# Will this change to a Trainium2 kernel pass its check?

The kernel runs 3 model parts in a row (electra, cnx2, lstm) on the 8 cores of one Trainium2 chip. It is written with Tile and Bass and kept as a source tree under src/, which a build step joins into one file. The check builds it, runs it in the instruction-level simulator with the race detector on, and compares the outputs with a reference. The source before the change passes.

## The change

~~~diff
--- a/src/cnx2/conv.py
+++ b/src/cnx2/conv.py
@@ -27,6 +27,7 @@
     copied = [(act, act(nc.scalar.activation(half("c_u", 0), us[0], Act.Copy)))]
     pe.hold(nc.vector, conved[1])
     copied.append((dve, dve(nc.vector.tensor_copy(out=half("c_u", 1), in_=us[1]))))
+    spin(env, s, (1, 0), 1)
     total = s.take((2, 1))[:, PAD:PAD + OWN]
     for h in range(2):
         copied[h][0].hold(nc.tensor, copied[h][1])
--- a/src/cnx2/layer.py
+++ b/src/cnx2/layer.py
@@ -1,7 +1,6 @@
 from src.cnx2 import conv, ffn, finish, prepare, response
 from src.common.exchange import Mail
 from src.common.pe import spin
-from src.electra import leave
 def run(env, s, loads):
     h_mail, a_mail, y_mail = ([Mail(env, f"c_{n}{h}", renew=h == 1) for h in range(2)] for n in "hay")
     z_mail = Mail(env, "c_z", renew=True)
@@ -18,18 +17,15 @@
         if b == 0:
             prepare.diagonals(env, s, 1, 2, 5)
         load(h_mail[1])
-        spin(env, s, (1, 0), (13, 16)[b])
-        if b == 1:
-            s.need(env.nc.gpsimd, "c_hall1")
-            leave.share(env, s)
+        spin(env, s, (1, 0), (13, 20)[b])
         ffn.up(env, s, b)
         response.share(env, s, b, z_mail)
         ffn.down(env, s, b, 0, a_mail, {1: lambda: response.weigh(env, s)})
         ffn.down(env, s, b, 1, y_mail, {})
         finish.add(env, s)
         response.factor(env, s)
+        load(y_mail[1])
         if b == 0:
-            load(y_mail[1])
             prepare.diagonals(env, s, 1, 5, 7)
         spin(env, s, (2, 0), 4)
         finish.add_weighed(env, s, b == 1)
--- a/src/electra/ffn.py
+++ b/src/electra/ffn.py
@@ -1,7 +1,7 @@
 from concourse import mybir
 from concourse.alu_op_type import AluOpType as Op
 from src.common import tables
-from src.common.pe import transpose
+from src.common.pe import spin, transpose
 from src.electra.config import D, KEEP
 from src.electra.rows import normalize
 Act = mybir.ActivationFunctionType
@@ -17,6 +17,7 @@
         ps = s.take(bank)[:, 0:KEEP]
         dve.hold(nc.tensor, marks[k])
         m = pe(transpose(env, ps, a["e_nx"][:, 128 * k:128 * k + 128], ident[0:KEEP, 0:KEEP]))
+        spin(env, s, (2, 0), 1 if k < 3 else 3)
         if k % 2:
             pe.hold(nc.scalar, m)
             evac.append((act, act(nc.scalar.activation(a["e_nT"][:, k, :], ps, Act.Identity, bias=col[:, 4 + k:5 + k], scale=col[:, k:k + 1]))))
--- a/src/electra/leave.py
+++ b/src/electra/leave.py
@@ -1,7 +1,7 @@
 from concourse import mybir
 from concourse.alu_op_type import AluOpType as Op
 from src.common.exchange import Mail
-from src.common.pe import transpose
+from src.common.pe import spin, transpose
 from src.electra.config import A_ROWS, B_ROWS, HALO, KEEP, WIN
 Act = mybir.ActivationFunctionType
 def turn(env, s, marks):
@@ -11,6 +11,7 @@
         ps = s.take(bank)[:, 0:WIN]
         dve.hold(nc.tensor, marks[k])
         m = pe(transpose(env, ps, a["e_nx"][0:WIN, 128 * k:128 * k + 128], ident[0:WIN, 0:WIN]))
+        spin(env, s, (2, 0), 1 if k < 3 else 5)
         if k % 2:
             pe.hold(nc.scalar, m)
             s.give(bank, act, act(nc.scalar.activation(xb[:, k, :], ps, Act.Identity, bias=col[:, 12 + k:13 + k], scale=col[:, 8 + k:9 + k])))
--- a/src/lstm/layer.py
+++ b/src/lstm/layer.py
@@ -2,6 +2,7 @@
 from src.common import tables
 from src.common.exchange import Mail
 from src.common.pe import spin
+from src.electra import leave
 from src.lstm import prepare, rows
 from src.lstm.config import GROUP, SLOTS, STEPS
 from src.lstm.post import Post
@@ -61,6 +62,8 @@
         rec.bias(i + 1)
         rec.gates_x(i + 1, range(0, 8))
     rec.share(i)
+    if i == 3:
+        leave.share(env, s)
     for name in names:
         if name.split(".")[1] in SENDS and not name.endswith("share_out"):
             stage(posts, name)
--- a/src/schedule.py
+++ b/src/schedule.py
@@ -27,12 +27,11 @@
         thin = lambda queue, a, b: lloads.w_back(env, queue)[a:b]
         w0, w1 = (cloads.weights(env, b) for b in range(2))
         electra.run(env, s, cloads.small(env, 0),
-                    lambda: w0[0:1] + thin("sp", 0, 18) + w0[1:] + lloads.initial(env),
+                    lambda: w0 + thin("sp", 0, 18) + lloads.initial(env),
                     lambda i: ((lloads.state(env), cloads.small(env, 1)), (thin("pool", 18, 32),))[i])
         w_in, mlp = lloads.w_in(env), lloads.mlp(env)
         wo, up, md = mlp[0:8], mlp[8:12], mlp[12:15]
-        pauses = [w1[0:1] + w_in[0:3], w1[1:] + w_in[3:6], w_in[6:8], lloads.mlp_small(env) + wo[0:2] + up[0:1], wo[2:4] + up[1:2],
-                  wo[4:6] + up[2:3], wo[6:8] + up[3:4], md[0:1], [], md[1:2], md[2:3]]
+        pauses = [w1[0:1], w1[1:] + w_in[0:6], w_in[6:8], up + lloads.mlp_small(env), wo[0:4], wo[4:8], md[0:1], [], md[1:2], [], md[2:3]]
         cnx2.run(env, s, pauses)
         posts = lstm.run(env, s, pauses)
         banks = [b[:] for b in env.arena.banks]
~~~

## Review

The diff adds calls of spin in src/cnx2/conv.py, src/electra/ffn.py and src/electra/leave.py and moves leave.share into src/lstm/layer.py. Where are spin, leave.share and the pauses list defined and called, and with which banks is spin called?

~~~text
$ grep -rnE 'spin\(|import.*spin|leave\.|def share|def transpose|pauses|def load\b|load\(' src
src/electra/layer.py:2:from src.common.pe import spin
src/electra/layer.py:14:    spin(env, s, (2, 0), 8)
src/electra/layer.py:16:    spin(env, s, (2, 0), 6)
src/electra/layer.py:23:    spin(env, s, (2, 0), 8)
src/electra/layer.py:24:    leave.turn(env, s, marks)
src/electra/leave.py:29:def share(env, s):
src/cnx2/layer.py:3:from src.common.pe import spin
src/cnx2/layer.py:8:    def load(mail):
src/cnx2/layer.py:20:        load(h_mail[1])
src/cnx2/layer.py:21:        spin(env, s, (1, 0), (13, 16)[b])
src/cnx2/layer.py:24:            leave.share(env, s)
src/cnx2/layer.py:32:            load(y_mail[1])
src/cnx2/layer.py:34:        spin(env, s, (2, 0), 4)
src/cnx2/response.py:6:def share(env, s, b, mail):
src/cnx2/conv.py:5:from src.common.pe import spin
src/cnx2/conv.py:36:    spin(env, s, (1, 0), 2)
src/cnx2/conv.py:65:def share(env, s, mails):
src/schedule.py:34:        pauses = [w1[0:1] + w_in[0:3], w1[1:] + w_in[3:6], w_in[6:8], lloads.mlp_small(env) + wo[0:2] + up[0:1], wo[2:4] + up[1:2],
src/schedule.py:36:        cnx2.run(env, s, pauses)
src/schedule.py:37:        posts = lstm.run(env, s, pauses)
src/schedule.py:41:    leave.store(env)
src/common/pe.py:4:def spin(env, s, bank, n):
src/common/pe.py:8:def transpose(env, out, src, ident):
src/lstm/recur.py:50:    def share(self, i):
src/lstm/layer.py:4:from src.common.pe import spin
src/lstm/layer.py:70:        spin(env, s, (3, 1), 5)
src/lstm/layer.py:75:        spin(env, s, (3, 1), 2)
src/lstm/post.py:60:    def share_x(self):
src/lstm/post.py:148:    def share_parts(self):
src/lstm/post.py:170:    def share_out(self):
src/build.py:76:        return load(module).resolve(there, f"{path_of(self.name)}:{line}")
src/build.py:88:            home, new = load(self.modules[n.value.id]).resolve(n.attr, at)
src/build.py:158:def load(name):
src/build.py:164:            load(m)
src/build.py:169:    load("src.main")
~~~

The grep printed the definition of spin at src/common/pe.py:4, leave.share at src/electra/leave.py:29 and the spin calls with banks (1, 0), (2, 0) and (3, 1). How does spin take and give its bank, and would it wait for a bank that is still held?

~~~text
$ cat -n src/common/pe.py | sed -n '1,40p'
1	def zero(env, bank):
2	    a = env.arena
3	    return env.nc.tensor.matmul(bank, lhsT=a["ones"][:], rhs=a["zeros"][:], start=True, stop=True)
4	def spin(env, s, bank, n):
5	    ps = s.take(bank)
6	    for _ in range(n):
7	        zero(env, ps)
8	def transpose(env, out, src, ident):
9	    return env.nc.tensor.matmul(out, lhsT=src, rhs=ident, start=True, stop=True)
~~~

Lines 4 to 7 of src/common/pe.py show that spin calls s.take on its bank and writes the bank with n start=True matmuls, and gives nothing back; whether take waits was not shown. Where are take, give, need and hold defined, and who uses banks by take?

~~~text
$ grep -rnE 'def (take|give|need|hold|mark|wait)|\.take\(|\.give\(|banks' src
src/electra/rows.py:26:        s.give((0, h), dve, m)
src/electra/rows.py:38:        ps = s.take((0, half))[0:KEEP, 0:HALF]
src/electra/leave.py:11:        ps = s.take(bank)[:, 0:WIN]
src/electra/leave.py:16:            s.give(bank, act, act(nc.scalar.activation(xb[:, k, :], ps, Act.Identity, bias=col[:, 12 + k:13 + k], scale=col[:, 8 + k:9 + k])))
src/electra/leave.py:19:            s.give(bank, dve, dve(nc.vector.tensor_scalar(out=xb[:, k, :], in0=ps, scalar1=col[:, 8 + k:9 + k], scalar2=col[:, 12 + k:13 + k], op0=Op.mult, op1=Op.add)))
src/electra/ffn.py:17:        ps = s.take(bank)[:, 0:KEEP]
src/electra/ffn.py:26:        s.give(bank, *evac[k])
src/electra/ffn.py:34:        bank = s.take(BANKS[g])
src/electra/ffn.py:45:        s.give(BANKS[g], act, done[g])
src/electra/ffn.py:56:        ps = s.take((0, half))[0:KEEP, 0:HALF]
src/electra/attend.py:20:            ps = s.take((n % 2, i))
src/electra/attend.py:25:        peaked[n] = dve(nc.vector.tensor_reduce(out=a["e_max"][:, n:n + 1], in_=a.banks[n % 2][:, :, 0:320], axis=mybir.AxisListType.XY, op=Op.max, negate=True))
src/electra/attend.py:30:        expd[n] = act(nc.scalar.activation(a["e_p"][:, n % 2, :].rearrange("p (i c) -> p i c", i=2), a.banks[n % 2][:, :, 0:320], Act.Exp,
src/electra/attend.py:33:            s.give((n % 2, i), act, expd[n])
src/electra/attend.py:41:        ps = s.take(bank)
src/electra/attend.py:50:        s.give(bank, act, copied[n])
src/electra/attend.py:53:        mx = s.take(bank)[0:64, 0:128]
src/electra/attend.py:61:        s.give(bank, dve, kept[n])
src/electra/qkv.py:14:        ps = s.take(bank)
src/electra/qkv.py:25:        s.give(bank, *copied[t])
src/electra/qkv.py:29:        qk, v = a.banks[2][:, t // 4, 128 * (t % 4):128 * (t % 4) + 128], a.banks[3][:, 0, 64 * t:64 * t + 64]
src/electra/qkv.py:38:        m = dve(nc.vector.tensor_scalar(out=a["e_qT"][:, cols], in0=a.banks[2][0:64, i, 0:width], scalar1=a["e_bqk32"][0:64, :], scalar2=0.125, op0=Op.add, op1=Op.mult))
src/electra/qkv.py:40:        s.give((2, i), act, act(nc.scalar.activation(a["e_kT"][:, cols], a.banks[2][64:128, i, 0:width], Act.Identity, bias=a["e_bqk32"][64:128, :])))
src/electra/qkv.py:57:    m = dve(nc.vector.tensor_copy(out=a["e_v"][:], in_=a.banks[3][:, 0, 0:320].rearrange("p (t e) -> p t e", t=TILES)))
src/electra/qkv.py:58:    s.give((3, 0), dve, m)
src/cnx2/response.py:26:    bank, den = s.take((0, 0))[:, PAD:PAD + 24], a["c_den"]
src/cnx2/response.py:33:    s.give((0, 0), dve, m)
src/cnx2/conv.py:13:        ps = s.take((0, h))[:, PAD:PAD + HALF]
src/cnx2/conv.py:24:    us = [a.banks[0][:, h, PAD:PAD + HALF].rearrange("p (k t) -> p k t", k=HK) for h in range(2)]
src/cnx2/conv.py:30:    total = s.take((2, 1))[:, PAD:PAD + OWN]
src/cnx2/conv.py:39:    s.give((2, 1), dve, m)
src/cnx2/conv.py:41:    squares = s.take((2, 0))[:, PAD:PAD + OWN]
src/cnx2/conv.py:45:        s.give((0, h), dve, m)
src/cnx2/conv.py:54:    s.give((2, 0), act, m)
src/cnx2/finish.py:19:    a, ps = env.arena, s.take(bank)[:, PAD:PAD + PART]
src/cnx2/finish.py:31:        s.give((2, h), dve, m)
src/cnx2/finish.py:42:            s.give((3, h), dve, marks[h])
src/cnx2/finish.py:51:        s.give((3, h), dve, m)
src/cnx2/ffn.py:13:        zero(env, s.take((k // 2, k % 2)))
src/cnx2/ffn.py:14:    ps = [s.take(bank)[:, PAD:PAD + POS] for bank in UP]
(84 lines in all)
~~~

The grep cut off before the definitions of take and give, which it did not show. src/common holds pe.py, and src/build.py joins modules; the effect of the diff's spins depends on how s.take waits. Does src/common/lines.py, a likely home because s carries lines of engine marks, hold take and give?

~~~text
$ cat -n src/common/lines.py | sed -n '1,75p'
1	from contextlib import contextmanager
2	class Line:
3	    def __init__(self, tc, name, step=1, fresh=False):
4	        self.sem, self.step, self.n, self.name = tc.alloc_semaphore(name, fresh=fresh), step, 0, name
5	    def __call__(self, inst):
6	        inst.then_inc(self.sem, self.step)
7	        self.n += self.step
8	        return self.n
9	    def hold(self, engine, mark):
10	        engine.wait_ge(self.sem, mark)
11	class Section:
12	    def __init__(self, env, done):
13	        self.env, self.done_at, self.board, self.credit = env, done, {}, {}
14	        self.pe, self.act, self.dve, self.pool = env.lines
15	    def done(self, line, mark, *names):
16	        whole = [self.env.arena[n][:] if isinstance(n, str) else self.env.arena.pair_of(n) for n in names]
17	        self.done_at.setdefault((line.sem, mark), []).extend(whole)
18	    def close_lines(self):
19	        for line in (*self.env.lines, *self.env.transfers):
20	            if line.n:
21	                self.done_at.setdefault((line.sem, line.n), [])
22	    def note(self, name, *marks):
23	        self.board[name] = marks
24	    def need(self, engine, *names):
25	        for name in names:
26	            for line, mark in self.board[name]:
27	                line.hold(engine, mark)
28	    def meet(self, *engines):
29	        for engine in engines:
30	            for line in self.env.lines:
31	                line.hold(engine, line.n)
32	    def give(self, bank, line, mark):
33	        self.credit[bank] = (line, mark)
34	    def take(self, bank):
35	        if bank in self.credit:
36	            line, mark = self.credit.pop(bank)
37	            line.hold(self.env.nc.tensor, mark)
38	        return self.env.arena.banks[bank[0]][:, bank[1], :]
39	@contextmanager
40	def section(env, name):
41	    done = {}
42	    with env.tc.tile_critical(name=name, done=done):
43	        sec = Section(env, done)
44	        yield sec
45	        sec.close_lines()
~~~

Lines 32 to 38 of src/common/lines.py show that take waits only if a credit exists for the bank, pops it, and otherwise returns the bank at once. So a spin on a bank whose reader has not given it yet would overwrite it. Which banks do the transposes in src/electra/ffn.py use, and is (2, 0) among them?

~~~text
$ cat -n src/electra/ffn.py | sed -n '1,75p'
1	from concourse import mybir
2	from concourse.alu_op_type import AluOpType as Op
3	from src.common import tables
4	from src.common.pe import transpose
5	from src.electra.config import D, KEEP
6	from src.electra.rows import normalize
7	Act = mybir.ActivationFunctionType
8	HALF = D // 2
9	GROUP = 4
10	BANKS = ((3, 0), (3, 1), (1, 0), (1, 1))
11	def up(env, s, marks, beside):
12	    nc, a, ident, col, pe, act, dve = env.nc, env.arena, env.arena["ident"], env.arena["col_a"], s.pe, s.act, s.dve
13	    evac = []
14	    s.need(nc.scalar, "col_a")
15	    for k in range(4):
16	        bank = (1 + k // 2, k % 2)
17	        ps = s.take(bank)[:, 0:KEEP]
18	        dve.hold(nc.tensor, marks[k])
19	        m = pe(transpose(env, ps, a["e_nx"][:, 128 * k:128 * k + 128], ident[0:KEEP, 0:KEEP]))
20	        if k % 2:
21	            pe.hold(nc.scalar, m)
22	            evac.append((act, act(nc.scalar.activation(a["e_nT"][:, k, :], ps, Act.Identity, bias=col[:, 4 + k:5 + k], scale=col[:, k:k + 1]))))
23	        else:
24	            pe.hold(nc.vector, m)
25	            evac.append((dve, dve(nc.vector.tensor_scalar(out=a["e_nT"][:, k, :], in0=ps, scalar1=col[:, k:k + 1], scalar2=col[:, 4 + k:5 + k], op0=Op.mult, op1=Op.add))))
26	        s.give(bank, *evac[k])
27	    tables.warm(env, s, Act.Gelu_apprx_tanh)
28	    beside()
29	    for line, m in evac:
30	        line.hold(nc.tensor, m)
31	    env.stream.hold(nc.tensor, "e_brow")
32	    done = []
33	    for g in range(4):
34	        bank = s.take(BANKS[g])
35	        env.stream.hold(nc.tensor, "e_wup", first=g + 1)
36	        for i in range(GROUP):
37	            m, ps = GROUP * g + i, bank[:, 128 * i:128 * i + KEEP]
38	            nc.tensor.matmul(ps, lhsT=a["e_brow"][:, 128 * m:128 * m + 128], rhs=a["ones"][:, 0:KEEP], start=True, stop=False)
39	            for k in range(4):
40	                mm = nc.tensor.matmul(ps, lhsT=a["e_wup"][:, k, 128 * m:128 * m + 128], rhs=a["e_nT"][:, k, :], start=False, stop=k == 3)
41	        mark = pe(mm)
42	        pe.hold(nc.scalar, mark)
43	        src = bank.rearrange("p (i c) -> p i c", i=GROUP)[:, :, 0:KEEP]
44	        done.append(act(nc.scalar.activation(a["e_hid"][:, GROUP * g:GROUP * g + GROUP, :], src, Act.Gelu_apprx_tanh)))
45	        s.give(BANKS[g], act, done[g])
46	    tables.warm(env, s, Act.Sqrt)
47	    s.done(pe, pe.n, "e_wup", "e_brow", "e_nT")
48	    s.done(act, act.n, "e_nT")
49	    s.done(dve, dve.n, "e_nT")
50	    return done
51	def down(env, s, hid):
52	    nc, a, vec, pe, pool = env.nc, env.arena, env.arena["e_vec"], s.pe, s.pool
53	    parts = []
54	    for half in range(2):
55	        env.stream.hold(nc.tensor, "e_wdown", first=half + 1)
56	        ps = s.take((0, half))[0:KEEP, 0:HALF]
57	        for k in range(16):
58	            if half == 0 and k % GROUP == 0:
59	                s.act.hold(nc.tensor, hid[k // GROUP])
60	            mm = nc.tensor.matmul(ps, lhsT=a["e_hid"][:, k, :], rhs=a["e_wdown"][:, k, HALF * half:HALF * half + HALF], start=k == 0, stop=k == 15)
61	        parts.append((ps, pe(mm)))
62	    s.note("e_weights_free", (pe, pe.n))
63	    marks = normalize(env, s, parts, "e_x1")
64	    s.dve.hold(nc.gpsimd, marks[-1])
65	    m = pool(nc.gpsimd.tensor_tensor(out=a["e_y0"][:], in0=a["e_nx"][:], in1=vec[:, 4, :], op=Op.mult))
66	    pool.hold(nc.gpsimd, m)
67	    s.note("e_y0", (pool, pool(nc.gpsimd.tensor_tensor(out=a["e_y0"][:], in0=a["e_y0"][:], in1=vec[:, 5, :], op=Op.add))))
68	    s.done(pe, pe.n, "e_hid", "e_wdown")
69	    s.done(s.act, s.act.n, "e_hid", "e_mv")
70	    s.done(s.dve, s.dve.n, "e_t", "e_stats", "e_mv", "e_nx")
71	    s.done(pool, pool.n, "e_vec", "e_bias", "e_x1", "e_nx", "e_y0")
72	    return marks
~~~

Yes: line 16 gives k = 2 bank (2, 0), and the new spin falls after the transpose and before the give on line 26, so take on it finds the credit popped. Hazards: this overwrite; the twin in leave.turn; leave.share without its need; pause list and stream order; the conv spin on (1, 0). What banks, needs and sends does src/electra/leave.py hold?

~~~text
$ cat -n src/electra/leave.py | sed -n '1,70p'
1	from concourse import mybir
2	from concourse.alu_op_type import AluOpType as Op
3	from src.common.exchange import Mail
4	from src.common.pe import transpose
5	from src.electra.config import A_ROWS, B_ROWS, HALO, KEEP, WIN
6	Act = mybir.ActivationFunctionType
7	def turn(env, s, marks):
8	    nc, a, ident, col, pe, act, dve, xb = env.nc, env.arena, env.arena["ident"], env.arena["col_a"], s.pe, s.act, s.dve, env.arena["c_xb"]
9	    for k in range(4):
10	        bank = (1 + k // 2, k % 2)
11	        ps = s.take(bank)[:, 0:WIN]
12	        dve.hold(nc.tensor, marks[k])
13	        m = pe(transpose(env, ps, a["e_nx"][0:WIN, 128 * k:128 * k + 128], ident[0:WIN, 0:WIN]))
14	        if k % 2:
15	            pe.hold(nc.scalar, m)
16	            s.give(bank, act, act(nc.scalar.activation(xb[:, k, :], ps, Act.Identity, bias=col[:, 12 + k:13 + k], scale=col[:, 8 + k:9 + k])))
17	        else:
18	            pe.hold(nc.vector, m)
19	            s.give(bank, dve, dve(nc.vector.tensor_scalar(out=xb[:, k, :], in0=ps, scalar1=col[:, 8 + k:9 + k], scalar2=col[:, 12 + k:13 + k], op0=Op.mult, op1=Op.add)))
20	    act.hold(nc.vector, act.n)
21	    dve.hold(nc.vector, dve.n)
22	    s.need(nc.vector, "edge")
23	    for i, edge in enumerate((slice(0, HALO), slice(WIN - HALO, WIN))):
24	        dve(nc.vector.tensor_scalar(out=xb[:, 0:4, edge], in0=xb[:, 0:4, edge], scalar1=a["edge"][:, i:i + 1], scalar2=None, op0=Op.mult))
25	    s.note("c_xb", (dve, dve.n))
26	    s.done(pe, pe.n, "e_nx")
27	    s.done(act, act.n, "col_a")
28	    s.done(dve, dve.n, "col_a")
29	def share(env, s):
30	    a, mail = env.arena, Mail(env, "e_y0")
31	    s.need(env.nc.gpsimd, "e_y0")
32	    mail.send(env, a["e_y0all"][:], a["e_y0"][:], "repeat", "R p f -> S p R f")
33	    mail.close(s, ["e_y0all"], ["e_y0"])
34	def store(env):
35	    nc, a, y = env.nc, env.arena, env.outs[0]
36	    al = a["e_y0all"]
37	    nc.sync.dma_start(out=y[256:640, :].rearrange("(r p) d -> p r d", p=B_ROWS), in_=al[HALO:HALO + B_ROWS, :, :])
38	    nc.sync.dma_start(out=y[0:256, :].rearrange("(r p) d -> p r d", p=A_ROWS), in_=al[WIN:KEEP, :, :])
~~~

Line 10 of src/electra/leave.py uses the same banks, so its k = 2 spin at (2, 0) also precedes the give on line 19. Line 31 needs the board entry e_y0, and line 32 sends e_y0 to e_y0all. In src/schedule.py, where the diff reorders queues: do electra, cnx2 and lstm share one section, and which stream calls precede them?

~~~text
$ cat -n src/schedule.py | sed -n '1,50p'
1	from src.cnx2 import layer as cnx2
2	from src.cnx2 import loads as cloads
3	from src.common import columns, constants, exchange
4	from src.common.lines import section
5	from src.common.map import place
6	from src.electra import layer as electra
7	from src.electra import leave
8	from src.electra import loads as eloads
9	from src.lstm import layer as lstm
10	from src.lstm import loads as lloads
11	from src.lstm import rows as lrows
12	def start(env, s):
13	    nc, groups = env.nc, env.stream.issue_groups
14	    x, small = eloads.first(env)
15	    env.stream.issue(s, x)
16	    env.read_core_index("sp")
17	    groups(s, nc.scalar, small[0:2], small[2:3], small[3:])
18	    constants.build(env, s, 3072)
19	    exchange.hello(env, s)
20	    env.read_core_index("pool")
21	    groups(s, nc.gpsimd, eloads.residual(env), eloads.rows(env), columns.loads(env, "e_stage", eloads.vectors(env)))
22	def run(env):
23	    place(env.arena)
24	    constants.identity(env)
25	    with section(env, "main") as s:
26	        start(env, s)
27	        thin = lambda queue, a, b: lloads.w_back(env, queue)[a:b]
28	        w0, w1 = (cloads.weights(env, b) for b in range(2))
29	        electra.run(env, s, cloads.small(env, 0),
30	                    lambda: w0[0:1] + thin("sp", 0, 18) + w0[1:] + lloads.initial(env),
31	                    lambda i: ((lloads.state(env), cloads.small(env, 1)), (thin("pool", 18, 32),))[i])
32	        w_in, mlp = lloads.w_in(env), lloads.mlp(env)
33	        wo, up, md = mlp[0:8], mlp[8:12], mlp[12:15]
34	        pauses = [w1[0:1] + w_in[0:3], w1[1:] + w_in[3:6], w_in[6:8], lloads.mlp_small(env) + wo[0:2] + up[0:1], wo[2:4] + up[1:2],
35	                  wo[4:6] + up[2:3], wo[6:8] + up[3:4], md[0:1], [], md[1:2], md[2:3]]
36	        cnx2.run(env, s, pauses)
37	        posts = lstm.run(env, s, pauses)
38	        banks = [b[:] for b in env.arena.banks]
39	        for line in (s.pe, s.act, s.dve):
40	            s.done(line, line.n, *banks)
41	    leave.store(env)
42	    lrows.store(env)
43	    for p in posts:
44	        p.store()
~~~

The output of src/electra/leave.py leaves open whether the entry e_y0, noted at src/electra/ffn.py line 67, is on the board of the section that src/lstm/layer.py uses. In src/lstm/layer.py, where the diff puts leave.share after rec.share(i): which section is s there, how are pauses consumed, and what precedes the send?

~~~text
$ cat -n src/lstm/layer.py | sed -n '1,80p'
1	from concourse import mybir
2	from src.common import tables
3	from src.common.exchange import Mail
4	from src.common.pe import spin
5	from src.lstm import prepare, rows
6	from src.lstm.config import GROUP, SLOTS, STEPS
7	from src.lstm.post import Post
8	from src.lstm.recur import Recurrence
9	Act = mybir.ActivationFunctionType
10	PLAN = {
11	    4: ["0.project"], 5: ["0.share_x"], 6: ["0.stats", "0.turn"], 7: ["0.up01"], 8: ["0.up2", "1.project"], 9: ["1.share_x", "0.down"],
12	    10: ["0.share_parts", "1.stats", "1.turn"], 11: ["0.total", "0.share_out", "1.up01"],
13	}
14	STORES = {8: "e_y0all", 9: "l_y1r"}
15	TAIL = ["2.project", "2.share_x", "1.up2", "1.down", "2.stats", "x 1.share_parts", "2.turn", "2.up", "2.down",
16	        "2.share_parts", "1.total", "1.share_out", "2.total", "2.share_out"]
17	SENDS = ("share_x", "share_parts", "share_out")
18	def run(env, s, loads):
19	    mails = {n: Mail(env, f"l_{n}") for n in ("x", "p0", "p1", "o0", "o1", "o2")}
20	    posts, rec = [Post(env, s, g, mails["x"], mails[f"p{g % 2}"], mails[f"o{g}"]) for g in range(3)], Recurrence(env, s)
21	    tables.warm(env, s, Act.Sigmoid)
22	    rows.gather(env, s)
23	    for i in range(STEPS):
24	        step(env, s, rec, posts, i)
25	        if loads:
26	            env.stream.issue(s, loads.pop(0), gate=(rec.mails[i % 2].sent, rec.mails[i % 2].sent.n))
27	        if i in STORES:
28	            s.done(rec.mails[i % 2].sent, rec.mails[i % 2].sent.n, STORES[i])
29	    assert not loads
30	    rec.close()
31	    rec.mails[(STEPS - 1) % 2].arrived.hold(env.nc.vector, rec.arrived[STEPS])
32	    posts[2].keep(STEPS - 1)
33	    tables.warm(env, s, Act.Sqrt)
34	    for name in TAIL:
35	        if name.startswith("x "):
36	            s.need(env.nc.gpsimd, "xall2")
37	        stage(posts, name.removeprefix("x "))
38	    return posts
39	def stage(posts, name):
40	    g, what = name.split(".")
41	    getattr(posts[int(g)], what)()
42	def step(env, s, rec, posts, i):
43	    nc, names = env.nc, PLAN.get(i, [])
44	    if i == 0:
45	        env.stream.hold(nc.tensor, "l_bin", "l_win", "l_wback")
46	        s.need(nc.tensor, "part", "l_start")
47	        rec.bias(0)
48	        rec.gates_h(0, stop=False)
49	        s.need(nc.tensor, "y1t_first0")
50	        rec.gates_x(0, (0, 1, 2, 6, 7, 8))
51	        s.need(nc.tensor, "y1t_first1")
52	        rec.ready = s.pe(rec.gates_x(0, (3, 4, 5, 9, 10, 11), stop=True))
53	        s.need(nc.tensor, "y1t")
54	    else:
55	        rec.gates_h(i)
56	        for e in (nc.vector, nc.gpsimd):
57	            rec.mails[(i - 1) % 2].arrived.hold(e, rec.arrived[i])
58	        posts[(i - 1) // GROUP].keep(i - 1)
59	    rec.cell(i)
60	    if i + 1 < STEPS:
61	        rec.bias(i + 1)
62	        rec.gates_x(i + 1, range(0, 8))
63	    rec.share(i)
64	    for name in names:
65	        if name.split(".")[1] in SENDS and not name.endswith("share_out"):
66	            stage(posts, name)
67	    if i + 1 < STEPS:
68	        rec.gates_x(i + 1, range(8, SLOTS))
69	    if i < 4:
70	        spin(env, s, (3, 1), 5)
71	    for name in names:
72	        if name.split(".")[1] not in SENDS or name.endswith("share_out"):
73	            stage(posts, name)
74	    if 4 < i < STEPS - 1:
75	        spin(env, s, (3, 1), 2)
76	    if i in (0, 1, 2):
77	        rows.turn(env, s, i)
78	    if i in (1, 2, 7):
79	        posts[{1: 0, 2: 1, 7: 2}[i]].residual()
80	    if i == 4:
~~~

Line 25 of src/schedule.py gives one section main to electra, cnx2 and lstm, so the e_y0 entry stays on its board, and src/lstm/layer.py lines 25 and 26 pop the rest of pauses. The send now comes later: where are e_y0, e_y0all and c_hall1 placed?

~~~text
$ grep -rnE 'e_y0|c_hall1|"edge"|place\(|def (send|close|done|issue|hold|pair_of)\b|l_wo\b|l_up\b|l_wup|l_wdown|l_md' src
src/electra/plan.py:24:KEPT = [("e_y0", (KEEP, D), BF16), ("e_y0all", (KEEP, HEADS, D), BF16)]
src/electra/leave.py:22:    s.need(nc.vector, "edge")
src/electra/leave.py:24:        dve(nc.vector.tensor_scalar(out=xb[:, 0:4, edge], in0=xb[:, 0:4, edge], scalar1=a["edge"][:, i:i + 1], scalar2=None, op0=Op.mult))
src/electra/leave.py:30:    a, mail = env.arena, Mail(env, "e_y0")
src/electra/leave.py:31:    s.need(env.nc.gpsimd, "e_y0")
src/electra/leave.py:32:    mail.send(env, a["e_y0all"][:], a["e_y0"][:], "repeat", "R p f -> S p R f")
src/electra/leave.py:33:    mail.close(s, ["e_y0all"], ["e_y0"])
src/electra/leave.py:36:    al = a["e_y0all"]
src/electra/ffn.py:65:    m = pool(nc.gpsimd.tensor_tensor(out=a["e_y0"][:], in0=a["e_nx"][:], in1=vec[:, 4, :], op=Op.mult))
src/electra/ffn.py:67:    s.note("e_y0", (pool, pool(nc.gpsimd.tensor_tensor(out=a["e_y0"][:], in0=a["e_y0"][:], in1=vec[:, 5, :], op=Op.add))))
src/electra/ffn.py:71:    s.done(pool, pool.n, "e_vec", "e_bias", "e_x1", "e_nx", "e_y0")
src/cnx2/layer.py:23:            s.need(env.nc.gpsimd, "c_hall1")
src/cnx2/plan.py:16:MAIL = [("c_hall0", (128, 8, HK * OWN), BF16), ("c_hall1", (128, 8, HK * OWN), BF16)]
src/cnx2/finish.py:15:    pool(nc.gpsimd.tensor_scalar(out=x[:, :, 0:HALO], in0=x[:, :, 0:HALO], scalar1=a["edge"][:, 0:1], scalar2=None, op0=Op.mult))
src/cnx2/finish.py:16:    s.note("c_x'", (pool, pool(nc.gpsimd.tensor_scalar(out=x[:, :, WIN - HALO:], in0=x[:, :, WIN - HALO:], scalar1=a["edge"][:, 1:2], scalar2=None, op0=Op.mult))))
src/cnx2/finish.py:17:    s.done(pool, pool.n, "c_x", "c_xb", f"c_lsb{b}", "edge")
src/cnx2/ffn.py:25:    s.need(nc.tensor, "c_hall1")
src/cnx2/ffn.py:37:    s.done(pe, pe.n, "c_hall0", "c_hall1", f"c_wup{b}")
src/schedule.py:23:    place(env.arena)
src/common/arena.py:26:    def pair_of(self, ap):
src/common/lines.py:9:    def hold(self, engine, mark):
src/common/lines.py:15:    def done(self, line, mark, *names):
src/common/stream.py:10:    def issue(self, s, loads, gate=None):
src/common/stream.py:30:    def hold(self, engine, *names, first=None):
src/common/constants.py:5:    ("half", (128, 4), F32), ("eps5", (128, 1), F32), ("eps6", (128, 1), F32), ("tiny", (128, 1), F32), ("edge", (128, 2), F32), ("edges", (128, 9), F32), ("warm", (1, 32), F32), ("hello", (1, 8), F32),
src/common/constants.py:25:    m = s.pool(env.nc.gpsimd.tensor_copy(out=env.arena["edge"][:], in_=env.arena["edges"][:, bass.ds(env.pid["pool"], 2)]))
src/common/constants.py:26:    s.note("edge", (s.pool, m))
src/common/constants.py:27:    s.done(s.pool, m, "edge", "edges")
src/common/exchange.py:13:    def send(self, env, dst, src, kind, pattern, **sizes):
src/common/exchange.py:20:    def close(self, s, dst, src):
src/common/map.py:6:def place(a):
src/lstm/recur.py:62:    def close(self):
src/lstm/layer.py:14:STORES = {8: "e_y0all", 9: "l_y1r"}
src/lstm/plan.py:4:MLP = [("l_wmup", (128, SLOTS, MID), BF16), ("l_wmdown", (128, 3, H), BF16), ("l_wo", (128, SLOTS, UNITS), BF16)]
src/lstm/post.py:38:        self.env.stream.hold(nc.tensor, "l_wo")
src/lstm/post.py:40:            mm = nc.tensor.matmul(ps, lhsT=a["l_tr"][:, c, :], rhs=a["l_wo"][:, weight_slot(c), :], start=c == 0, stop=c == SLOTS - 1)
src/lstm/post.py:58:        s.done(s.pe, m, "l_tr", "l_wo")
src/lstm/loads.py:26:    out = [Load("l_wo", a["l_wo"][r:128:8, :, :], wo[r]) for r in range(8)]
src/build.py:20:    return SRC.parent / (module.replace(".", "/") + ".py")
src/build.py:47:        self.prefix = "" if name == "src.main" else name.removeprefix("src.").replace(".", "_") + "__"
(44 lines in all)
~~~

The grep placed e_y0 and e_y0all in KEPT at src/electra/plan.py line 24, c_hall1 in MAIL at src/cnx2/plan.py line 16, and pointed to place at src/common/map.py line 6; addresses were not shown. In src/common/map.py, which tiles lie over KEPT and over the weights that the new pauses load earlier?

~~~text
$ cat -n src/common/map.py | sed -n '1,60p'
1	from src.cnx2 import plan as cnx2
2	from src.common import constants
3	from src.common.arena import TOTAL
4	from src.electra import plan as electra
5	from src.lstm import plan as lstm
6	def place(a):
7	    small = a.stack(0, constants.PLAN + cnx2.CONSTS + cnx2.SHARED + lstm.CONSTS)
8	    weights = a.stack(small, electra.WEIGHTS)
9	    assert a.stack(small, lstm.MLP + lstm.POST_ROWS) <= weights
10	    kept = a.stack(weights, electra.KEPT + cnx2.MAIL + cnx2.KEPT)
11	    state = a.stack(kept, lstm.STATE)
12	    bridge = a.stack(state, electra.CONSTS + electra.BRIDGE)
13	    work = max(a.stack(bridge, electra.FRONT), a.stack(bridge, electra.BACK), a.stack(state, cnx2.WORK))
14	    cweights = a.stack(work, cnx2.WEIGHTS)
15	    assert a.stack(work, lstm.POST) <= cweights
16	    end = a.stack(cweights, lstm.RECUR + lstm.STORED)
17	    assert end <= TOTAL
~~~

Apart from placement in src/common/map.py, the order of loads is open, because pauses now takes one list more in src/cnx2/layer.py than before. In src/common/stream.py, to which the grep pointed at lines 10 and 30, how do issue and hold order the queue, and does a gate block the engine?

~~~text
$ cat -n src/common/stream.py | sed -n '1,50p'
1	RING = 16
2	LOADED = 16
3	class Load:
4	    def __init__(self, name, dst, src):
5	        self.name, self.dst, self.src = name, dst, src
6	class Stream:
7	    def __init__(self, env):
8	        self.env, self.at, self.own, self.here = env, 0, 0, {}
9	        self.ring = [env.tc.alloc_semaphore(f"load{i}") for i in range(RING)]
10	    def issue(self, s, loads, gate=None):
11	        eng = self.env.nc.sync
12	        if gate and loads:
13	            gate[0].hold(eng, gate[1])
14	        for load in loads:
15	            slot, turn = self.at % RING, self.at // RING
16	            self.at += 1
17	            if turn:
18	                eng.wait_ge(self.ring[slot], LOADED * turn)
19	            self.start(s, eng, load, self.ring[slot], LOADED * (turn + 1))
20	    def issue_groups(self, s, eng, *groups):
21	        for group in groups:
22	            self.own += 1
23	            sem = self.env.tc.alloc_semaphore(f"own{self.own}")
24	            for load in group:
25	                self.start(s, eng, load, sem, LOADED * len(group))
26	    def start(self, s, eng, load, sem, count):
27	        eng.dma_start(out=load.dst, in_=load.src).then_inc(sem, LOADED)
28	        self.here.setdefault(load.name, []).append((sem, count))
29	        s.done_at.setdefault((sem, count), []).append(self.env.arena[load.name][:])
30	    def hold(self, engine, *names, first=None):
31	        for name in names:
32	            last = {sem.num: (sem, count) for sem, count in self.here[name][:first]}
33	            for sem, count in last.values():
34	                engine.wait_ge(sem, count)
~~~

Also open are the spins on (1, 0) in src/cnx2/layer.py, the extra load(y_mail[1]) in b = 1, and the c_hall1 need removed there. In src/cnx2/layer.py, how does load gate the pauses, and what stands before and after those changed lines?

~~~text
$ cat -n src/cnx2/layer.py | sed -n '1,50p'
1	from src.cnx2 import conv, ffn, finish, prepare, response
2	from src.common.exchange import Mail
3	from src.common.pe import spin
4	from src.electra import leave
5	def run(env, s, loads):
6	    h_mail, a_mail, y_mail = ([Mail(env, f"c_{n}{h}", renew=h == 1) for h in range(2)] for n in "hay")
7	    z_mail = Mail(env, "c_z", renew=True)
8	    def load(mail):
9	        env.stream.issue(s, loads.pop(0), gate=(mail.sent, mail.sent.n))
10	    s.meet(env.nc.scalar, env.nc.vector)
11	    for b in range(2):
12	        conv.norm(env, s, conv.conv(env, s, b, lambda k: k % 4 if b == 0 else k))
13	        conv.share(env, s, h_mail)
14	        if b == 0:
15	            finish.enter(env, s)
16	        finish.residual(env, s, b)
17	        prepare.fold_up(env, s, b)
18	        if b == 0:
19	            prepare.diagonals(env, s, 1, 2, 5)
20	        load(h_mail[1])
21	        spin(env, s, (1, 0), (13, 16)[b])
22	        if b == 1:
23	            s.need(env.nc.gpsimd, "c_hall1")
24	            leave.share(env, s)
25	        ffn.up(env, s, b)
26	        response.share(env, s, b, z_mail)
27	        ffn.down(env, s, b, 0, a_mail, {1: lambda: response.weigh(env, s)})
28	        ffn.down(env, s, b, 1, y_mail, {})
29	        finish.add(env, s)
30	        response.factor(env, s)
31	        if b == 0:
32	            load(y_mail[1])
33	            prepare.diagonals(env, s, 1, 5, 7)
34	        spin(env, s, (2, 0), 4)
35	        finish.add_weighed(env, s, b == 1)
36	    for h in range(2):
37	        s.need(env.nc.gpsimd, f"c_y1{h}")
38	        m = h_mail[h].send(env, env.arena["y1all"][:, h, :, :], env.arena["c_y1"][:, h, :], "repeat", "R p f -> S p R f")
39	        s.note(f"y1all{h}", (h_mail[h].arrived, m))
40	        h_mail[h].close(s, [f"c_hall{h}", "y1all"], [f"c_h{h}", "c_y1"])
41	        for mail in (a_mail[h], y_mail[h]):
42	            mail.close(s, ["c_recv"], ["c_send"])
43	    z_mail.close(s, ["c_sizes"], ["c_ssq"])
~~~

src/common/map.py line 10 stacks KEPT apart from the MLP weights of line 9, src/common/stream.py line 13 gates loads on a sync wait, and src/cnx2/layer.py line 9 pops one list per load. The k = 2 overwrite is settled by printed lines. Does the check report the race that those lines predict?

## Verdict

1. The change puts a spin on bank (2, 0) after each transpose in src/electra/ffn.py (line 19) and src/electra/leave.py (line 13), adds a spin on (1, 0) in conv, moves leave.share into lstm and reorders loads.
2. Before, take (src/common/lines.py lines 34 to 38) popped the credit of a bank if it had one, the transpose wrote it, the evacuation read it, and give stored the new credit, on which the next take waited.
3. At k = 2 the bank is (2, 0) (ffn.py line 16). Line 17 takes it, and line 26 gives it after the evacuation. The new spin lies between, so its take finds no credit and waits for nothing. zero (src/common/pe.py lines 1 to 7) then writes the whole bank on the tensor engine while the vector engine (lines 24 and 25) waits just for the transpose mark m and reads it. Nothing orders that read and the zero write. leave.py lines 10 to 19 repeat this. At k = 3 the credit exists and the spin waits.
4. leave.share: one section (schedule.py line 25) keeps the e_y0 entry; map.py line 10 keeps e_y0 apart from line 9. The conv spin on (1, 0) takes a bank that line 36 already takes, with a take of (2, 1) and no give between.
5. Open: Mail internals and the exact release times of bytes under the earlier loads were not read; a cycle there is judged less likely. The bank (2, 0) overwrite weighs most and should fire.

Forecast: data race.

## The check

~~~text
tile_stack_electra_cnx2_lstm.py: 41 modules, 1595 lines
E   concourse.bass_interp.WorkerRaceCondition: Worker process crashed during simulation: 4 (exit code 1), 8 (exit code 1)
E   Worker 4 raised bass_rust.PsumBankConflict: PSUM bank conflict (core 3): DVE READ(pair2) and the earlier PE WRITE(pair2) both use PSUM bank 4, partitions 0-31, and nothing orders them: the earlier instruction is PE instruction #158 and engine DVE is only synchronized with PE instructions through #157. Two engines may not access one 2048-byte PSUM bank within the same 32-partition quadrant at the same time, reads included and whether or not their bytes overlap (here partitions 0-127 on PE and 0-127 on DVE): the bank is one single-ported RAM per partition and the hardware does not arbitrate. On trn2 the NEFF runs to completion and NRT reports TRAINIUM_NC_ERROR_TYPE_PSUM_COLLISION (NRT_EXEC_COMPLETED_WITH_ERR, code 1004), a colliding read can return corrupted data and a colliding Activation or DVE write is mostly dropped; measured for every pairing of a PE write, an Activation read or write and a DVE read or write in one block, clean across quadrants and across banks. Order the two with a semaphore wait, or put them on different banks. (neuron-cc's scheduler fences such pairs, in a 
E   Prior Instruction I-717 :  PE Matmult out=[dt.float32@pair2_set:[[1024, 128], [1, 512]]] in=[dt.bfloat16@timed_kernel/zeros_100_set:[[512, 128], [1, 512]], dt.bfloat16@timed_kernel/ones_97_set:[[128, 128], [1, 128]]] start_tensor_calc=True stop_tensor_calc=True tile_size=(128, 128) tile_position=(0, 0)  layer=timed_kernel
E   Current Instruction I-719 : DVE TensorScalarPtr wait:S[pe]>=32 out=[dt.bfloat16@timed_kernel/e_nT_183_set+172:[[344, 128], [1, 86]]] in=[dt.float32@pair2_set:[[1024, 128], [1, 86]], dt.float32@timed_kernel/col_a_165_set+2:[[16, 128], [1, 1]], dt.float32@timed_kernel/col_a_165_set+6:[[16, 128], [1, 1]]] op0=AluOpType.mult reverse0=False op1=AluOpType.add reverse1=False apply_transpose=False is_tensor_scalar_addr=False is_scalar_tensor_tensor=False is_tensor_tensor_scan=False negate_second_output=False  update:S[dve]++1 layer=timed_kernel
E   Prior WRITE AP: PhysicalAccessPattern(ap=[[1024, 128], [1, 512]], offset=0, dtype=dt.float32, dynamic_ap_info=None, memref='pair2', memsetref='pair2_set', shape_register=None, bass_ap=None)
E   Current READ AP: PhysicalAccessPattern(ap=[[1024, 128], [1, 86]], offset=0, dtype=dt.float32, dynamic_ap_info=None, memref='pair2', memsetref='pair2_set', shape_register=None, bass_ap=None)
E   Prior Instruction Traceback:
E     File "test_sim_stack_electra_cnx2_lstm.py", line 1161, in test_tile_stack_electra_cnx2_lstm
E       _rtest()
E     File "test_sim_stack_electra_cnx2_lstm.py", line 867, in test_tile_stack_electra_cnx2_lstm
E       _ret = tile_stack_electra_cnx2_lstm_kernel(tc, ins, outs)
E     File "src/main.py:13, in tile_stack_electra_cnx2_lstm_kernel
E       schedule__run(common_env__Env(tc, ins, outs))
E     File "src/schedule.py:29, in schedule__run
E       electra_layer__run(env, s, cnx2_loads__small(env, 0),
E     File "src/electra/layer.py:17, in electra_layer__run
E       hid = electra_ffn__up(env, s, marks, lambda: cnx2_prepare__diagonals(env, s, 0, 3, 7))
E     File "src/electra/ffn.py:20, in electra_ffn__up
E       common_pe__spin(env, s, (2, 0), 1 if k < 3 else 3)
E     File "src/common/pe.py:7, in common_pe__spin
E       common_pe__zero(env, ps)
E     File "src/common/pe.py:3, in common_pe__zero
E       return env.nc.tensor.matmul(bank, lhsT=a["ones"][:], rhs=a["zeros"][:], start=True, stop=True)
E   Current Instruction Traceback:
E     File "test_sim_stack_electra_cnx2_lstm.py", line 1161, in test_tile_stack_electra_cnx2_lstm
E       _rtest()
E     File "test_sim_stack_electra_cnx2_lstm.py", line 867, in test_tile_stack_electra_cnx2_lstm
E       _ret = tile_stack_electra_cnx2_lstm_kernel(tc, ins, outs)
E     File "src/main.py:13, in tile_stack_electra_cnx2_lstm_kernel
E       schedule__run(common_env__Env(tc, ins, outs))
E     File "src/schedule.py:29, in schedule__run
E       electra_layer__run(env, s, cnx2_loads__small(env, 0),
E     File "src/electra/layer.py:17, in electra_layer__run
E       hid = electra_ffn__up(env, s, marks, lambda: cnx2_prepare__diagonals(env, s, 0, 3, 7))
E     File "src/electra/ffn.py:26, in electra_ffn__up
E       evac.append((dve, dve(nc.vector.tensor_scalar(out=a["e_nT"][:, k, :], in0=ps, scalar1=col[:, k:k + 1], scalar2=col[:, 4 + k:5 + k], op0=electra_ffn__Op.mult, op1=electra_ffn__Op.add))))
E   (The other workers' errors are in this exception's `raised`, and on stderr.)
1 failed
~~~

## Finding the cause

The check answered that a race is reported: the zero matmul of spin at src/electra/ffn.py line 20 against the DVE evacuation at line 26 on bank 4, (2, 0). A replacement bank should hold no unread data there, unless a credit makes take wait for the reader. In src/electra/layer.py, what runs before and between the two transpose loops?

~~~text
$ cat -n src/electra/layer.py | sed -n '1,40p'
1	from src.cnx2 import prepare as cnx2
2	from src.common.pe import spin
3	from src.electra import attend, ffn, leave, loads, qkv, rows
4	from src.lstm import prepare as lstm
5	def run(env, s, small, behind_mix, by_pool):
6	    issue, groups = env.stream.issue, env.stream.issue_groups
7	    env.stream.hold(env.nc.sync, "e_wv")
8	    issue(s, loads.second(env) + small)
9	    qkv.run(env, s)
10	    attend.run(env, s)
11	    issue(s, loads.third(env) + behind_mix(), gate=s.board["e_mix_sent"][0])
12	    rows.between(env, s)
13	    groups(s, env.nc.gpsimd, *by_pool(0))
14	    spin(env, s, (2, 0), 8)
15	    marks = rows.mix_out(env, s)
16	    spin(env, s, (2, 0), 6)
17	    hid = ffn.up(env, s, marks, lambda: cnx2.diagonals(env, s, 0, 3, 7))
18	    cnx2.cols(env, s, 1, (2, 0))
19	    lstm.initial(env, s, (2, 1))
20	    groups(s, env.nc.gpsimd, *by_pool(1))
21	    cnx2.diagonals(env, s, 1, 0, 2)
22	    marks = ffn.down(env, s, hid)
23	    spin(env, s, (2, 0), 8)
24	    leave.turn(env, s, marks)
~~~

src/electra/layer.py lines 12 to 17 put rows.between and mix_out before the first loop, and lines 18 to 24 put cols, initial and down between the loops. Which lines of src/electra name bank (3, 0) or (3, 1), or take a bank by a variable?

~~~text
$ grep -rnE '\(3, |banks\[3\]|bank = |take\(|give\(|, bank\)|, bank[,)]' src/electra
src/electra/rows.py:26:        s.give((0, h), dve, m)
src/electra/rows.py:38:        ps = s.take((0, half))[0:KEEP, 0:HALF]
src/electra/leave.py:10:        bank = (1 + k // 2, k % 2)
src/electra/leave.py:11:        ps = s.take(bank)[:, 0:WIN]
src/electra/leave.py:17:            s.give(bank, act, act(nc.scalar.activation(xb[:, k, :], ps, Act.Identity, bias=col[:, 12 + k:13 + k], scale=col[:, 8 + k:9 + k])))
src/electra/leave.py:20:            s.give(bank, dve, dve(nc.vector.tensor_scalar(out=xb[:, k, :], in0=ps, scalar1=col[:, 8 + k:9 + k], scalar2=col[:, 12 + k:13 + k], op0=Op.mult, op1=Op.add)))
src/electra/ffn.py:10:BANKS = ((3, 0), (3, 1), (1, 0), (1, 1))
src/electra/ffn.py:16:        bank = (1 + k // 2, k % 2)
src/electra/ffn.py:17:        ps = s.take(bank)[:, 0:KEEP]
src/electra/ffn.py:27:        s.give(bank, *evac[k])
src/electra/ffn.py:35:        bank = s.take(BANKS[g])
src/electra/ffn.py:46:        s.give(BANKS[g], act, done[g])
src/electra/ffn.py:57:        ps = s.take((0, half))[0:KEEP, 0:HALF]
src/electra/attend.py:20:            ps = s.take((n % 2, i))
src/electra/attend.py:33:            s.give((n % 2, i), act, expd[n])
src/electra/attend.py:40:        p, pt, bank = a["e_p"][:, n % 2, :], a["e_pT"][:, n % 2, :, :], (2, n % 2)
src/electra/attend.py:41:        ps = s.take(bank)
src/electra/attend.py:50:        s.give(bank, act, copied[n])
src/electra/attend.py:52:        pt, t, bank = a["e_pT"][:, n % 2, :, :], ORDER[n], (3, n % 2)
src/electra/attend.py:53:        mx = s.take(bank)[0:64, 0:128]
src/electra/attend.py:61:        s.give(bank, dve, kept[n])
src/electra/qkv.py:13:        bank = (t % 2, t // 2 % 2)
src/electra/qkv.py:14:        ps = s.take(bank)
src/electra/qkv.py:25:        s.give(bank, *copied[t])
src/electra/qkv.py:29:        qk, v = a.banks[2][:, t // 4, 128 * (t % 4):128 * (t % 4) + 128], a.banks[3][:, 0, 64 * t:64 * t + 64]
src/electra/qkv.py:40:        s.give((2, i), act, act(nc.scalar.activation(a["e_kT"][:, cols], a.banks[2][64:128, i, 0:width], Act.Identity, bias=a["e_bqk32"][64:128, :])))
src/electra/qkv.py:57:    m = dve(nc.vector.tensor_copy(out=a["e_v"][:], in_=a.banks[3][:, 0, 0:320].rearrange("p (t e) -> p t e", t=TILES)))
src/electra/qkv.py:58:    s.give((3, 0), dve, m)
~~~

The two prepare modules matter too, since src/electra/layer.py lines 18 and 19 run them between the loops. Which banks does the module src/lstm/prepare.py take and give, and is (3, 1) or (3, 0) among them?

~~~text
$ grep -rnE '\(3, |banks\[|take\(|give\(|bank' src/lstm/prepare.py
4:def initial(env, s, bank):
10:    ps = s.take(bank).bitcast(BF16)
17:    s.give(bank, s.dve, m2)
25:    columns.turn(env, s, "l_stage", 27, (3, 1), "l_col", "l_colb")
28:    m = fold.bias(env, s, a["l_wmup"], SLOTS, 3, a["l_colb"][:, 12:24], col[:, 24:27], a["l_bmup"][:], (3, 1))
~~~

The grep on src/lstm/prepare.py leaves the cnx2 module. In src/cnx2/prepare.py, which banks do cols and diagonals, called at src/electra/layer.py lines 17, 18 and 21, take and give?

~~~text
$ grep -rnE '\(3, |banks\[|take\(|give\(|bank|^def ' src/cnx2/prepare.py
5:def cols(env, s, b, bank):
7:    columns.turn(env, s, f"c_stage{b}", COLS, bank, f"c_col{b}", f"c_colb{b}")
11:def diagonals(env, s, b, first, last):
18:def fold_up(env, s, b):
22:    fold.bias(env, s, w, KT, MT, a[f"c_colb{b}"][:, COL["b"]:COL["b"] + KT], col[:, COL["b_up"]:COL["b_up"] + MT], a[f"c_bup{b}"][:], (3, 1))
~~~

The race message also leaves open how attend uses its banks before the first loop. In src/electra/attend.py, which bank does line 41 take and which does line 53 take, and are both given after their last reader?

~~~text
$ cat -n src/electra/attend.py | sed -n '10,70p'
10	def run(env, s):
11	    nc, a, ident, mix = env.nc, env.arena, env.arena["ident"], env.arena["e_mixT"]
12	    pe, act, dve, pool = s.pe, s.act, s.dve, s.pool
13	    mail = Mail(env, "e_mix")
14	    nc.gpsimd.memset(mix[:, 0:HALO], 0.0)
15	    zeros = pool(nc.gpsimd.memset(mix[:, A_AT - HALO - 2:A_AT], 0.0))
16	    scored, peaked, expd, normed, turned, copied, mixed, kept = ({} for _ in range(8))
17	    def scores(n):
18	        t = ORDER[n]
19	        for i in range(2):
20	            ps = s.take((n % 2, i))
21	            mm = nc.tensor.matmul(ps[:, 0:320], lhsT=a["e_qT"][:, 128 * t:128 * t + 128], rhs=a["e_kT"][:, 320 * i:320 * i + 320], start=True, stop=True)
22	        scored[n] = pe(mm)
23	    def peak(n):
24	        pe.hold(nc.vector, scored[n])
25	        peaked[n] = dve(nc.vector.tensor_reduce(out=a["e_max"][:, n:n + 1], in_=a.banks[n % 2][:, :, 0:320], axis=mybir.AxisListType.XY, op=Op.max, negate=True))
26	    def soften(n):
27	        dve.hold(nc.scalar, peaked[n])
28	        if n >= 2:
29	            pe.hold(nc.scalar, turned[n - 2])
30	        expd[n] = act(nc.scalar.activation(a["e_p"][:, n % 2, :].rearrange("p (i c) -> p i c", i=2), a.banks[n % 2][:, :, 0:320], Act.Exp,
31	                                           bias=a["e_max"][:, n:n + 1], accum_out=a["e_sum"][:, n:n + 1]))
32	        for i in range(2):
33	            s.give((n % 2, i), act, expd[n])
34	    def normalize(n):
35	        p, total = a["e_p"][:, n % 2, :], a["e_sum"][:, n:n + 1]
36	        act.hold(nc.vector, expd[n])
37	        dve.hold(nc.vector, dve(nc.vector.reciprocal(total, total)))
38	        normed[n] = dve(nc.vector.tensor_scalar_mul(p, p, total))
39	    def turn(n):
40	        p, pt, bank = a["e_p"][:, n % 2, :], a["e_pT"][:, n % 2, :, :], (2, n % 2)
41	        ps = s.take(bank)
42	        dve.hold(nc.tensor, normed[n])
43	        for k in range(TILES):
44	            mm = nc.tensor.transpose(ps.bitcast(BF16)[:, 128 * k:128 * k + 128], p[:, 128 * k:128 * k + 128], ident[:])
45	        turned[n] = pe(mm)
46	        pe.hold(nc.scalar, turned[n])
47	        if n >= 2:
48	            pe.hold(nc.scalar, mixed[n - 2])
49	        copied[n] = act(nc.scalar.activation(pt, ps.bitcast(BF16)[:, 0:640].rearrange("p (k c) -> p k c", k=TILES), Act.Copy))
50	        s.give(bank, act, copied[n])
51	    def combine(n):
52	        pt, t, bank = a["e_pT"][:, n % 2, :, :], ORDER[n], (3, n % 2)
53	        mx = s.take(bank)[0:64, 0:128]
54	        act.hold(nc.tensor, copied[n])
55	        for k in range(TILES):
56	            mm = nc.tensor.matmul(mx, lhsT=a["e_v"][:, k, :], rhs=pt[:, k, :], start=k == 0, stop=k == TILES - 1)
57	        mixed[n] = pe(mm)
58	        pe.hold(nc.vector, mixed[n])
59	        at = HALO + 128 * (t - 2) if t >= 2 else A_AT + 128 * t
60	        kept[n] = dve(nc.vector.tensor_scalar(out=mix[:, at:at + 128], in0=mx, scalar1=a["e_bv32"][:], scalar2=None, op0=Op.add))
61	        s.give(bank, dve, kept[n])
62	    s.need(nc.tensor, "e_qk", "e_v")
63	    scores(0)
64	    scores(1)
65	    peak(0)
66	    soften(0)
67	    peak(1)
68	    for n in range(TILES + 1):
69	        if n + 1 < TILES:
70	            soften(n + 1)
~~~

The greps showed (3, 1) taken at src/electra/attend.py line 53 and given at 61, and in the up loop taken at src/electra/ffn.py line 35 and given at 46. The conv spin on (1, 0) is still untested past the crash. Does src/cnx2/conv.py read (1, 0) between the new spin and the old one?

~~~text
$ cat -n src/cnx2/conv.py | sed -n '8,60p'
8	HALF = HK * OWN
9	def conv(env, s, b, source):
10	    nc, a, out = env.nc, env.arena, []
11	    s.need(nc.tensor, "c_xb", f"c_diag{b}")
12	    for h in range(2):
13	        ps = s.take((0, h))[:, PAD:PAD + HALF]
14	        for i in range(HK):
15	            for j in range(TAPS):
16	                mm = nc.tensor.matmul(ps[:, OWN * i:OWN * i + OWN], lhsT=a[f"c_diag{b}"][:, KT * j + HK * h + i, :],
17	                                      rhs=a["c_xb"][:, source(HK * h + i), j:j + OWN], start=j == 0, stop=j == TAPS - 1)
18	        out.append(s.pe(mm))
19	    s.done(s.pe, s.pe.n, f"c_diag{b}", "c_xb")
20	    return out
21	def norm(env, s, conved):
22	    nc, a, pe, act, dve = env.nc, env.arena, s.pe, s.act, s.dve
23	    mean, std, rstd = a["c_mean"], a["c_std"], a["c_rstd"]
24	    us = [a.banks[0][:, h, PAD:PAD + HALF].rearrange("p (k t) -> p k t", k=HK) for h in range(2)]
25	    half = lambda name, h: a[name][:, HK * h:HK * h + HK, :]
26	    pe.hold(nc.scalar, conved[0])
27	    copied = [(act, act(nc.scalar.activation(half("c_u", 0), us[0], Act.Copy)))]
28	    pe.hold(nc.vector, conved[1])
29	    copied.append((dve, dve(nc.vector.tensor_copy(out=half("c_u", 1), in_=us[1]))))
30	    spin(env, s, (1, 0), 1)
31	    total = s.take((2, 1))[:, PAD:PAD + OWN]
32	    for h in range(2):
33	        copied[h][0].hold(nc.tensor, copied[h][1])
34	        for k in range(HK * h, HK * h + HK):
35	            mm = nc.tensor.matmul(total, lhsT=a["ones"][:], rhs=a["c_u"][:, k, :], start=k == 0, stop=k == KT - 1)
36	    m = pe(mm)
37	    spin(env, s, (1, 0), 2)
38	    pe.hold(nc.vector, m)
39	    m = dve(nc.vector.tensor_scalar(out=mean[:], in0=total, scalar1=1.0 / CH, scalar2=None, op0=Op.mult))
40	    s.give((2, 1), dve, m)
41	    dve.hold(nc.vector, m)
42	    squares = s.take((2, 0))[:, PAD:PAD + OWN]
43	    act.hold(nc.vector, copied[0][1])
44	    for h in range(2):
45	        m = dve(nc.vector.tensor_tensor(out=half("c_c", h), in0=us[h], in1=repeat(mean[:], HK), op=Op.subtract))
46	        s.give((0, h), dve, m)
47	        dve.hold(nc.scalar, m)
48	        m = act(nc.scalar.activation(half("c_sq", h), half("c_c", h), Act.Square))
49	        act.hold(nc.tensor, m)
50	        for k in range(HK * h, HK * h + HK):
51	            mm = nc.tensor.matmul(squares, lhsT=a["ones"][:], rhs=a["c_sq"][:, k, :], start=k == 0, stop=k == KT - 1)
52	    m = pe(mm)
53	    pe.hold(nc.scalar, m)
54	    m = act(nc.scalar.activation(std[:], squares, Act.Sqrt, scale=1.0 / CH, bias=a["eps6"][:]))
55	    s.give((2, 0), act, m)
56	    act.hold(nc.vector, m)
57	    m = dve(nc.vector.reciprocal(rstd[:], std[:]))
58	    dve.hold(nc.vector, m)
59	    for h in range(2):
60	        out = a[f"c_h{h}"][:].rearrange("p (k t) -> p k t", k=HK)
~~~

A further question from the diff is the moved leave.share, whose mail now closes in lstm. In src/common/exchange.py, how do send at line 13 and close at line 20 wait for and release tiles?

~~~text
$ cat -n src/common/exchange.py | sed -n '1,40p'
1	from src.common.lines import Line
2	ARRIVED = 16
3	class Mail:
4	    def __init__(self, env, name, renew=False):
5	        self.name, self.renew, self.outs = name, renew, []
6	        self.arrived = Line(env.tc, f"{name}_in", ARRIVED, fresh=True)
7	        env.transfers.append(self.arrived)
8	        self.own(env)
9	    def own(self, env):
10	        self.sent = Line(env.tc, f"{self.name}_out{len(self.outs) or ''}", env.nc.gpsimd.remote_dma_broadcast_local_sem_inc)
11	        self.outs.append(self.sent)
12	        env.transfers.append(self.sent)
13	    def send(self, env, dst, src, kind, pattern, **sizes):
14	        if self.renew and self.sent.n:
15	            self.own(env)
16	        env.nc.gpsimd.remote_dma_broadcast_einops(dst, src, self.arrived.sem, self.sent.sem, sizes=sizes or None, **{kind: pattern})
17	        self.arrived.n += ARRIVED
18	        self.sent.n += self.sent.step
19	        return self.arrived.n
20	    def close(self, s, dst, src):
21	        s.done(self.arrived, self.arrived.n, *dst)
22	        for sent in self.outs:
23	            s.done(sent, sent.n, *src)
24	def hello(env, s):
25	    a, mail = env.arena, Mail(env, "hello")
26	    s.need(env.nc.gpsimd, "half")
27	    mail.send(env, a["hello"][:].rearrange("p (r f) -> p r f", f=1), a["half"][0:1, 0:1], "repeat", "R p f -> S p R f")
28	    mail.close(s, ["hello"], ["half"])
~~~

The choice of a replacement bank also depends on what else runs before the first loop. In src/electra/rows.py, which banks does between, called at src/electra/layer.py line 12, use, and is (3, 1) among them by a variable?

~~~text
$ cat -n src/electra/rows.py | sed -n '1,55p'
1	from concourse import mybir
2	from concourse.alu_op_type import AluOpType as Op
3	from src.cnx2 import prepare
4	from src.common import columns, norm
5	from src.common.constants import edge_masks
6	from src.electra.config import D, EPS, HEADS, KEEP
7	Act = mybir.ActivationFunctionType
8	HALF = D // 2
9	def between(env, s):
10	    nc, a, vec, x1, pool = env.nc, env.arena, env.arena["e_vec"], env.arena["e_x1"], s.pool
11	    columns.turn(env, s, "e_stage", 16, (0, 1), "col_a")
12	    edge_masks(env, s)
13	    env.stream.hold(nc.gpsimd, "e_res", "e_vec")
14	    s.note("e_x1", (pool, pool(nc.gpsimd.tensor_tensor(out=x1[:], in0=a["e_res"][:], in1=vec[:, 0, :], op=Op.add))))
15	    pool(nc.gpsimd.tensor_tensor(out=a["e_bias"][:], in0=vec[:, 2, :], in1=vec[:, 3, :], op=Op.add))
16	    s.done(pool, pool.n, "e_res", "e_bias")
17	    prepare.cols(env, s, 0, (0, 1))
18	    prepare.diagonals(env, s, 0, 0, 3)
19	def normalize(env, s, parts, residual):
20	    nc, a, t, nx, dve = env.nc, env.arena, env.arena["e_t"], env.arena["e_nx"], s.dve
21	    s.need(nc.vector, residual)
22	    for h in range(2):
23	        cols = slice(HALF * h, HALF * h + HALF)
24	        s.pe.hold(nc.vector, parts[h][1])
25	        m = dve(nc.vector.tensor_tensor(out=t[:, cols], in0=parts[h][0], in1=a["e_x1"][:, cols], op=Op.add))
26	        s.give((0, h), dve, m)
27	        dve.hold(nc.vector, m)
28	        norm.row_chunk_stats(env, s, a["e_stats"], h, t[:, cols])
29	    m = norm.row_scale(env, s, a["e_stats"], 2, a["e_mv"][:], EPS)
30	    dve.hold(nc.vector, m)
31	    return [norm.row_normal(env, s, nx[:, 128 * k:128 * k + 128], t[:, 128 * k:128 * k + 128], a["e_mv"]) for k in range(4)]
32	def mix_out(env, s):
33	    nc, a, vec, x1, pe, pool = env.nc, env.arena, env.arena["e_vec"], env.arena["e_x1"], s.pe, s.pool
34	    parts = []
35	    env.stream.hold(nc.tensor, "e_wo")
36	    s.need(nc.tensor, "e_mixR")
37	    for half in range(2):
38	        ps = s.take((0, half))[0:KEEP, 0:HALF]
39	        for h in range(HEADS):
40	            mm = nc.tensor.matmul(ps, lhsT=a["e_mixR"][:, h, :], rhs=a["e_wo"][:, h, HALF * half:HALF * half + HALF], start=h == 0, stop=h == HEADS - 1)
41	        parts.append((ps, pe(mm)))
42	    s.done(pe, pe.n, "e_mixR", "e_wo")
43	    marks = normalize(env, s, parts, "e_x1")
44	    s.dve.hold(nc.gpsimd, marks[-1])
45	    m = pool(nc.gpsimd.tensor_tensor(out=x1[:], in0=a["e_nx"][:], in1=vec[:, 1, :], op=Op.mult))
46	    pool.hold(nc.gpsimd, m)
47	    s.note("e_x1", (pool, pool(nc.gpsimd.tensor_tensor(out=x1[:], in0=x1[:], in1=a["e_bias"][:], op=Op.add))))
48	    return marks
~~~

src/cnx2/conv.py shows no reader of (1, 0) between lines 30 and 37, src/common/exchange.py shows send as a broadcast with close as releases, and src/electra/rows.py passes (0, 1) and (0, half). At the spins, line 20 of src/electra/ffn.py and line 14 of src/electra/leave.py, (3, 1) carries its credit or is idle. Does moving both spins to (3, 1) pass?

The message names PE instruction I-717, the zero matmul of spin at src/electra/ffn.py line 20, and DVE instruction I-719, the evacuation at line 26, both on PSUM bank 4, the tensor pair2 at half 0, which is (2, 0). At k = 2 line 16 gives that bank; take on line 17 finds no credit, since the spin on line 14 of src/electra/layer.py popped it, the transpose on line 19 gets pe mark 32, and spin on line 20 takes (2, 0) again without any credit, because give comes on line 27. DVE waits just for S[pe] >= 32, the transpose, so the later zero, which increments nothing, is unordered with the read. The added spin on line 20 set it off; the added line 14 of src/electra/leave.py repeats it for k = 2.

~~~diff
--- a/src/electra/ffn.py
+++ b/src/electra/ffn.py
@@ -17,7 +17,7 @@
         ps = s.take(bank)[:, 0:KEEP]
         dve.hold(nc.tensor, marks[k])
         m = pe(transpose(env, ps, a["e_nx"][:, 128 * k:128 * k + 128], ident[0:KEEP, 0:KEEP]))
-        spin(env, s, (2, 0), 1 if k < 3 else 3)
+        spin(env, s, (3, 1), 1 if k < 3 else 3)
         if k % 2:
             pe.hold(nc.scalar, m)
             evac.append((act, act(nc.scalar.activation(a["e_nT"][:, k, :], ps, Act.Identity, bias=col[:, 4 + k:5 + k], scale=col[:, k:k + 1]))))
--- a/src/electra/leave.py
+++ b/src/electra/leave.py
@@ -11,7 +11,7 @@
         ps = s.take(bank)[:, 0:WIN]
         dve.hold(nc.tensor, marks[k])
         m = pe(transpose(env, ps, a["e_nx"][0:WIN, 128 * k:128 * k + 128], ident[0:WIN, 0:WIN]))
-        spin(env, s, (2, 0), 1 if k < 3 else 5)
+        spin(env, s, (3, 1), 1 if k < 3 else 5)
         if k % 2:
             pe.hold(nc.scalar, m)
             s.give(bank, act, act(nc.scalar.activation(xb[:, k, :], ps, Act.Identity, bias=col[:, 12 + k:13 + k], scale=col[:, 8 + k:9 + k])))
~~~

The race on bank 4 likely disappears in both loops, since neither loop uses (3, 1) and its earlier readers gave credits in attend and in the up loop. The check likely passes; a fault in the moved leave.share or in the new load order is the remaining risk.

~~~text
tile_stack_electra_cnx2_lstm.py: 41 modules, 1595 lines
Relative error of output 0 in the simulator: 4.167e-03
Relative error of output 1 in the simulator: 5.071e-03
Relative error of output 2 in the simulator: 5.989e-03
1 passed
~~~

The fix was run again with one part left out at a time (lines of the changed kernel):
- src/electra/ffn.py:20: needed; without it: E   concourse.bass_interp.WorkerRaceCondition: Worker process crashed during simulation: 1 (exit code 1), 3 (exit code 1), 5 (exit code 1)
- src/electra/leave.py:14: needed; without it: E   concourse.bass_interp.WorkerRaceCondition: Worker process crashed during simulation: 2 (exit code 1), 3 (exit code 1), 4 (exit code 1), 5 (exit code 1), 6 (exit code 1), 7 (exit code 1), 8 (exit c

## Why

In src/electra/ffn.py the k = 2 transpose writes bank (2, 0), and give on line 27 stores the credit for the evacuation on line 26. The added spin on line 20 takes (2, 0) before that give, finds no credit and writes zeros there, while DVE waits for S[pe] >= 32, the transpose, not for the later zero matmul. The check named that matmul and that read on PSUM bank 4. src/electra/leave.py line 14 has the same pattern. With both spins on (3, 1) the check passed; with either edit left out WorkerRaceCondition came back, though those two printed lines name no bank. In these runs, a spin on (2, 0) between the k = 2 transpose and its give raced in ffn.py, while spins in the same places on (3, 1), and the source without them, held.

Read before the verdict: src/common/pe.py:1-40, src/common/lines.py:1-75, src/electra/ffn.py:1-75, src/electra/leave.py:1-70, src/schedule.py:1-50, src/lstm/layer.py:1-80, src/common/map.py:1-60, src/common/stream.py:1-50, src/cnx2/layer.py:1-50.
